# Will this change to a Trainium2 kernel pass its check?

The kernel runs 3 model parts in a row (opt, t5dec, granited) on the 8 cores of one Trainium2 chip. It is written with Tile and Bass and kept as a source tree under src/, which a build step joins into one file. The check builds it, runs it in the instruction-level simulator with the race detector on, and compares the outputs with a reference. The source before the change passes.

## The change

~~~diff
--- a/src/common/vectors.py
+++ b/src/common/vectors.py
@@ -1,10 +1,10 @@
 from src.common.consts import boot, const
 from src.common.kit import BF16, F32, G, J, P
 class ByFeature:
-    def __init__(self, kit, vectors):
-        self.kit, self.count = kit, {name: v.shape[0] for name, v in vectors.items()}
+    def __init__(self, kit, name, vectors, ring):
+        self.kit, self.name, self.count = kit, name, {name: v.shape[0] for name, v in vectors.items()}
         self.rows = J * sum(self.count.values())
-        self.raw = kit.arena.tile("row", [self.rows, 4 * P], BF16, 1)
+        self.raw = kit.arena.place(f"raw_{name}", kit.arena.plan[ring][0], [self.rows, 4 * P], BF16)
         at = 0
         for name, v in vectors.items():
             n = J * self.count[name]
@@ -16,7 +16,7 @@
         cols = self.raw[:].rearrange("n (p g) -> n g p", g=G)
         for g in range(G):
             kit.nc.tensor.transpose(ps[:, g * rows : (g + 1) * rows], cols[:, g, :], kit.ident[:rows, :rows])
-        out = const(kit, "v_features", [P, rows // J, J * G], F32)
+        out = const(kit, f"v_{self.name}", [P, rows // J, J * G], F32)
         kit.nc.vector.tensor_copy(out=out[:].rearrange("p n (j g) -> p (n j) g", g=G), in_=ps[:, : G * rows].rearrange("p (g n) -> p n g", g=G))
         at, parts = 0, {}
         for name, n in self.count.items():
--- a/src/opt/chain.py
+++ b/src/opt/chain.py
@@ -8,18 +8,21 @@
 from src.opt.config import CHUNKS, EPS, LAYERS, SCALE
 class Opt:
     def __init__(self, kit):
-        self.kit, self.xs, self.v, self.done, self.result = kit, None, None, Counter(), {}
+        self.kit, self.xs, self.v, self.done, self.result = kit, None, {}, Counter(), {}
         self.stage = Counter()
         self.hids = Permits(2)
     def own_tokens(self):
-        yield from self.kit.stream.need("optxown")
+        yield from self.kit.stream.need("optown")
         yield lambda: self.done[0, "projected"] > 0
         self.xs = intake.own_tokens(self.kit)
     def take_vectors(self, v):
-        kit, self.v = self.kit, v
+        kit = self.kit
+        self.v |= v
+        if "b_q" not in v:
+            return
         b = const(kit, "o_bq8", [P, LAYERS, 2], F32)
         kit.nc.vector.tensor_scalar(out=b[:], in0=v["b_q"], scalar1=SCALE, scalar2=None, op0=ALU.mult)
-        v["b_q"] = b
+        self.v["b_q"] = b
     def passed(self, l, *names):
         for n in names:
             self.done[l, n] += 1
@@ -45,7 +48,7 @@
             if l:
                 h = yield from self.normed(c, l, "g_a", "b_a")
             else:
-                h = yield from intake.normed(kit, c, lambda: self.v and (self.v["g_a"][:, 0, :], self.v["b_a"][:, 0, :]))
+                h = yield from intake.normed(kit, c, lambda: (self.v["g_a"][:, 0, :], self.v["b_a"][:, 0, :]))
             yield lambda: l == 0 or done[l - 1, "attended"] == CHUNKS
             if c == 0:
                 self.cache = attention.Cache(kit)
--- a/src/opt/intake.py
+++ b/src/opt/intake.py
@@ -5,10 +5,10 @@
 from src.common.weave import Soon
 from src.opt.config import CHUNKS, EPS
 OWN = CHUNKS * CHUNK.n
-STAGED = [("row", 0), ("t_ck", 0), ("t_cv", 0)]
+STAGED = ("t_ck", "t_cv", "row")
+WARM = 36
 def rows(kit, c):
-    ring, k = STAGED[c]
-    tile = kit.arena.place(f"x_rows{c}", kit.arena.plan[ring][k], [P, D], BF16)
+    tile = kit.arena.place(f"x_rows{c}", kit.arena.plan[STAGED[c]][0], [P, D], BF16)
     src = kit.ins["opt_x"][c * P : (c + 1) * P, :]
     kit.stream.fill(tile, [(tile[:, a : a + D // 2], src[:, a : a + D // 2]) for a in (0, D // 2)])
     return tile
@@ -16,14 +16,10 @@
     raw = kit.arena.place("x_raw", kit.arena.plan["o_hid"][0], [OWN, D], BF16)
     x, pid = kit.ins["opt_x"], kit.nc.sync.partition_id()
     spans = [(0, FIRST, 0), (FIRST, CHUNK.n - FIRST, CORES * FIRST)] + [(c * CHUNK.n, CHUNK.n, c * P) for c in (1, 2)]
-    for at, own, first in spans:
-        kit.nc.sync.dma_start(out=raw[at : at + own, :], in_=x[bass.ds(pid * own + first, own), :])
+    kit.stream.fill(raw, [(raw[at : at + own, :], x[bass.ds(pid * own + first, own), :]) for at, own, first in spans])
     return raw
-def plan(kit, *names):
-    for n in names:
-        kit.stream.plan(f"optx{n}", 0, lambda n=n: own_rows(kit) if n == "own" else rows(kit, n))
 def own_tokens(kit):
-    raw, ps, out = kit.stream.get("optxown"), kit.arena.turn(), []
+    raw, ps, out = kit.stream.get("optown"), kit.arena.turn(), []
     for k, cols in enumerate(by_feature(raw[:])):
         kit.flip(ps[:, k * OWN : (k + 1) * OWN], cols)
     turned = ps[:, : 16 * OWN].rearrange("p (k c i) -> p c k i", c=CHUNKS, i=CHUNK.n)
@@ -32,13 +28,18 @@
         kit.nc.vector.tensor_copy(out=CHUNK.grid(x[:]), in_=turned[:, c])
         out.append(x)
     return out
+def warm(kit):
+    acc = kit.arena.acc()
+    for n in range(WARM):
+        kit.nc.tensor.matmul(acc[:, :P], lhsT=kit.ident[:], rhs=kit.ident[:], start=True, stop=True)
 def normed(kit, c, gain_bias):
     nc, out = kit.nc, kit.boxes.full(c)
     yield from kit.stream.need(f"optx{c}")
     x = kit.stream.get(f"optx{c}")
     norm.rows(kit, x[:], EPS)
     yield Soon(5.5)
-    yield lambda: gain_bias() is not None
+    if not c:
+        warm(kit)
     gain, bias = gain_bias()
     order, cols, slots = kit.ident if c else kit.order_0, by_feature(x[:]), CHUNK.slots(out)
     for first in range(0, len(cols), 4):
--- a/src/opt/weights.py
+++ b/src/opt/weights.py
@@ -1,17 +1,18 @@
 from src.common import vectors
 from src.common.kit import G, J, P
-def features(kit):
-    return {n: kit.ins["opt_" + n] for n in ("g_a", "b_a", "b_o", "g_m", "b_m", "b_down")}
+FIRST_VECTORS = ("g_a", "b_a")
+def features(kit, first):
+    return {n: kit.ins["opt_" + n] for n in (FIRST_VECTORS if first else ("b_o", "g_m", "b_m", "b_down"))}
 def biases(kit):
-    i = kit.ins
-    rows = [i["opt_" + n].rearrange("l (a p) -> (l a) p", p=P) for n in ("b_q", "b_k", "b_v")]
-    parts = [vectors.interleaved(kit, "b_up", i["opt_b_up"]), vectors.transposed(kit, "b_qkv", rows)]
-    yield [next(p) for p in parts]
-    up, cols = [next(p) for p in parts]
-    v = {"b_up": up}
-    for n, name in enumerate(("b_q", "b_k", "b_v")):
-        v[name] = cols[:, 4 * n : 4 * n + 4].rearrange("p (l a) -> p l a", a=2)
-    yield v
+    rows = [kit.ins["opt_" + n].rearrange("l (a p) -> (l a) p", p=P) for n in ("b_q", "b_k", "b_v")]
+    part = vectors.transposed(kit, "b_qkv", rows)
+    yield next(part)
+    cols = next(part)
+    yield {n: cols[:, 4 * a : 4 * a + 4].rearrange("p (l a) -> p l a", a=2) for a, n in enumerate(("b_q", "b_k", "b_v"))}
+def hidden_biases(kit):
+    part = vectors.interleaved(kit, "b_up", kit.ins["opt_b_up"])
+    yield next(part)
+    yield {"b_up": next(part)}
 def by_feature(w):
     return w.rearrange("(j p g) n -> p j (g n)", j=J, g=G)
 def square(kit, w):
--- a/src/schedule.py
+++ b/src/schedule.py
@@ -37,7 +37,7 @@
     def __init__(self, kit):
         self.kit = kit
         consts.identity(kit)
-        self.features = ByFeature(kit, opt_weights.features(kit) | t5_weights.features(kit))
+        self.features = ByFeature(kit, "first", opt_weights.features(kit, True), "x_out")
         self.biases = opt_weights.biases(kit)
         next(self.biases)
         consts.make(kit)
@@ -46,11 +46,13 @@
         self.loads()
     def loads(self):
         kit = self.kit
-        intake.plan(kit, 0)
+        rows = [lambda c=c: kit.stream.plan(f"optx{c}", 0, lambda: intake.rows(kit, c)) for c in range(3)]
+        rows[0]()
         opt_weights.plan_attention(kit, 0, "vk")
-        intake.plan(kit, "own", 1)
+        rows[1]()
         opt_weights.plan_attention(kit, 0, "q")
-        intake.plan(kit, 2)
+        kit.stream.plan("optown", 0, lambda: intake.own_rows(kit))
+        rows[2]()
         opt_weights.plan_attention(kit, 0, "o")
         opt_weights.plan_up(kit, 0)
         kit.stream.plan("slower", 0, kit.stream.slower)
@@ -73,13 +75,19 @@
         for c in (1, 2):
             w.add(lambda c=c: CHUNKS + self.opt.stage[c], self.opt.chain(c))
         w.add(LATE, self.turn_vectors())
-        w.add(LATE, self.opt.own_tokens())
+        w.add(CHUNKS - 1, self.opt.own_tokens())
         w.add(LATE, self.outputs())
         w.run()
     def turn_vectors(self):
-        self.vectors = self.features.turn()
-        yield
-        self.opt.take_vectors(self.vectors | next(self.biases))
+        kit = self.kit
+        yield 1.9
+        self.opt.take_vectors(self.features.turn() | next(self.biases))
+        features = ByFeature(kit, "features", opt_weights.features(kit, False) | t5_weights.features(kit), "x_out")
+        biases = opt_weights.hidden_biases(kit)
+        next(biases)
+        yield 12.0
+        self.vectors = features.turn()
+        self.opt.take_vectors(self.vectors | next(biases))
     def prepare(self):
         kit = self.kit
         yield lambda: self.opt.done[0, "projected"] == 3
~~~

## Review

The change moves vector rows onto the ring of x_out and splits the bias loads. This read asks how the arena places tiles at explicit addresses.

~~~text
$ cat -n src/common/arena.py | sed -n '1,29p'
1	from concourse import bass
2	from src.common.kit import BF16, F32, P
3	BANK = 2048
4	ACC, SCORE, TURN = (0, 1, 2), (3, 5), (7,)
5	class Arena:
6	    def __init__(self, kit, stack, plan):
7	        tc = kit.tc
8	        self.sbuf = stack.enter_context(tc.tile_pool(name="arena", bufs=1))
9	        self.psum = stack.enter_context(tc.tile_pool(name="banks", bufs=1, space=bass.MemoryType.PSUM))
10	        self.plan, self.count = plan, {}
11	    def next(self, ring, slots):
12	        n = self.count[ring] = self.count.get(ring, -1) + 1
13	        return n % slots
14	    def place(self, name, offset, shape, dtype):
15	        return self.sbuf.tile(list(shape), dtype, name=name, tag=name, offset=offset)
16	    def tile(self, ring, shape, dtype, k=None):
17	        offsets = self.plan[ring]
18	        if k is None:
19	            k = self.next(ring, len(offsets))
20	        return self.place(f"{ring}{k}", offsets[k], shape, dtype)
21	    def banks(self, kind, banks, shape, dtype, k=None):
22	        k = banks[self.next(kind, len(banks)) if k is None else k]
23	        return self.psum.tile(list(shape), dtype, name=f"{kind}{k}", tag=f"{kind}{k}", offset=k * BANK)
24	    def acc(self):
25	        return self.banks("acc", ACC, [P, 512], F32)
26	    def score(self, k):
27	        return self.banks("sc", SCORE, [P, 2, 512], F32, k)
28	    def turn(self):
29	        return self.banks("tp", TURN, [P, 1024], BF16)
~~~

own_rows now goes through the stream's fill. This read asks how a planned fill is issued, on which DMA queue, how need and get consume it, and whether an entry may be asked for out of plan order.

~~~text
$ cat -n src/common/stream.py | sed -n '1,74p'
1	import math
2	from src.common.kit import BF16, P
3	SLOT = 4096
4	PARTS = 4
5	class Stream:
6	    def __init__(self, kit):
7	        self.kit = kit
8	        self.offsets = kit.arena.plan["w"]
9	        self.open, self.held, self.views, self.tiles, self.due = list(range(len(self.offsets))), {}, {}, {}, {}
10	        self.lanes = [kit.tc.alloc_semaphore(f"lane{n}") for n in range(3)]
11	        self.loads, self.clock, self.queue = 0, 0.0, []
12	        self.run, self.pace = 512, 3.6
13	        self.stores, self.finished = [], False
14	    def plan(self, name, slots, load):
15	        self.queue.append((name, slots, load))
16	    def slower(self):
17	        self.lanes, self.run, self.pace = self.lanes[:2], 256, 4.8
18	    def loader(self):
19	        while self.queue:
20	            name, slots, load = self.queue.pop(0)
21	            if slots:
22	                yield lambda: len(self.open) >= slots
23	            self.name, self.tiles[name] = name, []
24	            self.views[name] = load()
25	            self.due[name] = self.clock
26	            yield
27	        self.finished = True
28	        for out, box in self.stores:
29	            self.kit.nc.sync.dma_start(out=out, in_=box)
30	    def store(self, out, box):
31	        if self.finished:
32	            self.kit.nc.sync.dma_start(out=out, in_=box)
33	        else:
34	            self.stores.append((out, box))
35	    def need(self, *names):
36	        yield lambda: all(n in self.views for n in names)
37	        yield max(0.0, max(self.due[n] for n in names) - self.kit.weaver.now)
38	    def get(self, name):
39	        return self.views[name]
40	    def free(self, *names):
41	        for n in names:
42	            self.open += self.held.pop(n)
43	            del self.views[n]
44	    def extend(self, offsets):
45	        self.open += range(len(self.offsets), len(self.offsets) + len(offsets))
46	        self.offsets = self.offsets + offsets
47	    def slot(self):
48	        k = self.open.pop(0)
49	        self.held.setdefault(self.name, []).append(k)
50	        self.tiles[self.name].append(self.kit.arena.place(f"w{k}", self.offsets[k], [P, SLOT], BF16))
51	        return self.tiles[self.name][-1]
52	    def fill(self, tile, moves):
53	        sync = self.kit.nc.sync
54	        lane = self.lanes[self.loads % len(self.lanes)]
55	        self.loads += 1
56	        size = sum(math.prod(src.shape) for _, src in moves) / (P * SLOT)
57	        self.clock = max(self.clock, self.kit.weaver.now) + self.pace * size
58	        with self.kit.tc.tile_critical(name=f"load{self.loads}", done={(lane, 16 * len(moves)): [tile]}):
59	            for out, src in moves:
60	                sync.dma_start(out=out, in_=src).then_inc(lane, 16)
61	    def flat(self, src):
62	        n, tile = src.shape[1], self.slot()
63	        ways = max(1, min(4, n // self.run))
64	        runs = [t.rearrange("p (r n) -> p r n", n=n if ways == 1 else self.run) for t in (tile[:, :n], src)]
65	        self.fill(tile, [[r[:, a::ways, :] for r in runs] for a in range(ways)])
66	        return tile[:, :n]
67	    def blocks(self, src):
68	        _, a, n = src.shape
69	        tile = self.slot()
70	        view = tile[:, : a * n].rearrange("p (a n) -> p a n", n=n)
71	        runs = [(at, min(at + self.run, n)) for at in range(0, n, self.run)]
72	        step = a if len(runs) > 1 else -(-a // PARTS)
73	        self.fill(tile, [[t[:, b : b + step, at:end] for t in (view, src)] for at, end in runs for b in range(0, a, step)])
74	        return view
~~~

stream.py shows that fill wraps its moves in a critical section counted on lanes. schedule.py is the file where the change adds yields of 1.9 and 12.0. This read asks in what order the constructor, the loads and the woven chains are set up.

~~~text
$ cat -n src/schedule.py | sed -n '1,80p'
1	from contextlib import ExitStack
2	from concourse import mybir
3	from src.common import collect, consts
4	from src.common.arena import Arena
5	from src.common.exchange import Exchange
6	from src.common.groups import CHUNK, FIRST
7	from src.common.kit import CORES, TABLES, P, Kit
8	from src.common.mailbox import Mailboxes
9	from src.common.pipeline import Pipeline
10	from src.common.stream import Stream
11	from src.common.vectors import ByFeature
12	from src.common.weave import Permits, Weaver
13	from src.granited import weights as granite_weights
14	from src.granited.layer import Granite
15	from src.layout import plan
16	from src.opt import intake
17	from src.opt import weights as opt_weights
18	from src.opt.chain import Opt
19	from src.t5dec import weights as t5_weights
20	from src.t5dec.layer import Layer as T5
21	SENDS = 60
22	E = mybir.EngineType
23	BY_HAND = {E.PE, E.Activation, E.DVE, E.Pool}
24	LOADS, CRITICAL, CHUNKS, SOURCE, KEYS, LATE = 0, 1, 10, 15, 16, 20
25	def run(tc, ins, outs):
26	    kit = Kit(tc, ins, outs)
27	    with ExitStack() as stack:
28	        kit.arena = Arena(kit, stack, plan())
29	        kit.boxes = Mailboxes(kit)
30	        kit.exchange = Exchange(kit, stack, kit.boxes.all, SENDS)
31	        kit.weaver, kit.stream, kit.pipeline = Weaver(kit), Stream(kit), Pipeline(kit)
32	        kit.rows, kit.scores = Permits(len(kit.arena.plan["row"])), Permits(2)
33	        stack.enter_context(tc.manual_schedule(engines=BY_HAND))
34	        kit.nc.scalar.preload_act_table_set(TABLES)
35	        Program(kit).run()
36	class Program:
37	    def __init__(self, kit):
38	        self.kit = kit
39	        consts.identity(kit)
40	        self.features = ByFeature(kit, opt_weights.features(kit) | t5_weights.features(kit))
41	        self.biases = opt_weights.biases(kit)
42	        next(self.biases)
43	        consts.make(kit)
44	        consts.masks(kit)
45	        self.opt = Opt(kit)
46	        self.loads()
47	    def loads(self):
48	        kit = self.kit
49	        intake.plan(kit, 0)
50	        opt_weights.plan_attention(kit, 0, "vk")
51	        intake.plan(kit, "own", 1)
52	        opt_weights.plan_attention(kit, 0, "q")
53	        intake.plan(kit, 2)
54	        opt_weights.plan_attention(kit, 0, "o")
55	        opt_weights.plan_up(kit, 0)
56	        kit.stream.plan("slower", 0, kit.stream.slower)
57	        t5_weights.plan_source_weights(kit)
58	        t5_weights.plan_source(kit, 0)
59	        opt_weights.plan_down(kit, 0)
60	        opt_weights.plan_attention(kit, 1, "vkqo")
61	        t5_weights.plan_source(kit, 1)
62	        opt_weights.plan_up(kit, 1)
63	        opt_weights.plan_down(kit, 1)
64	        for q in (2, 3):
65	            t5_weights.plan_source(kit, q)
66	        t5_weights.plan_layer(kit)
67	        granite_weights.plan(kit)
68	    def run(self):
69	        kit, w = self.kit, self.kit.weaver
70	        w.add(LOADS, kit.stream.loader())
71	        w.add(CRITICAL, self.critical())
72	        w.add(SOURCE, self.prepare())
73	        for c in (1, 2):
74	            w.add(lambda c=c: CHUNKS + self.opt.stage[c], self.opt.chain(c))
75	        w.add(LATE, self.turn_vectors())
76	        w.add(LATE, self.opt.own_tokens())
77	        w.add(LATE, self.outputs())
78	        w.run()
79	    def turn_vectors(self):
80	        self.vectors = self.features.turn()
~~~

schedule.py imports the weaver from src.common.weave. This read asks what the weaver does with a yielded float, a Soon and a callable, and how the priority number passed to add picks the next chain.

~~~text
$ cat -n src/common/weave.py | sed -n '1,40p'
1	class Soon(float):
2	    pass
3	class Task:
4	    def __init__(self, gen, rank):
5	        self.gen, self.rank, self.ready, self.cond, self.soon = gen, rank, 0.0, None, False
6	    def runnable(self):
7	        return self.cond is None or self.cond()
8	class Weaver:
9	    def __init__(self, kit):
10	        self.kit, self.now, self.tasks = kit, 0.0, []
11	    def add(self, rank, gen):
12	        task = Task(gen, rank if callable(rank) else lambda: rank)
13	        task.ready = self.now
14	        self.tasks.append(task)
15	    def pick(self):
16	        able = [t for t in self.tasks if t.runnable()]
17	        assert able, f"at {self.now:.0f} us every task waits for another"
18	        self.now = max(self.now, min(t.ready for t in able))
19	        return min((t for t in able if t.ready <= self.now), key=lambda t: (not t.soon, t.rank()))
20	    def run(self):
21	        while self.tasks:
22	            task = self.pick()
23	            before = self.kit.pe
24	            try:
25	                item = next(task.gen)
26	            except StopIteration:
27	                self.tasks.remove(task)
28	                item = None
29	            self.now += self.kit.pe - before
30	            task.soon = isinstance(item, Soon)
31	            task.cond, task.ready = (item, self.now) if callable(item) else (None, self.now + (item or 0.0))
32	class Permits:
33	    def __init__(self, n):
34	        self.open = list(range(n))
35	    def free(self):
36	        return bool(self.open)
37	    def take(self):
38	        return self.open.pop(0)
39	    def give(self, k):
40	        self.open.append(k)
~~~

The weaver treats numbers as delays in its own clock, and schedule.py shows Opt.chain for chunks 1 and 2 ranked by stage. This read asks where chain.py reads self.v, and whether each read waits until its vector is present.

~~~text
$ cat -n src/opt/chain.py | sed -n '1,74p'
1	from collections import Counter
2	from src.common import norm, residual
3	from src.common.consts import const
4	from src.common.groups import CHUNK
5	from src.common.kit import ALU, BF16, F32, P
6	from src.common.weave import Permits
7	from src.opt import attention, ffn, intake, weights
8	from src.opt.config import CHUNKS, EPS, LAYERS, SCALE
9	class Opt:
10	    def __init__(self, kit):
11	        self.kit, self.xs, self.v, self.done, self.result = kit, None, None, Counter(), {}
12	        self.stage = Counter()
13	        self.hids = Permits(2)
14	    def own_tokens(self):
15	        yield from self.kit.stream.need("optxown")
16	        yield lambda: self.done[0, "projected"] > 0
17	        self.xs = intake.own_tokens(self.kit)
18	    def take_vectors(self, v):
19	        kit, self.v = self.kit, v
20	        b = const(kit, "o_bq8", [P, LAYERS, 2], F32)
21	        kit.nc.vector.tensor_scalar(out=b[:], in0=v["b_q"], scalar1=SCALE, scalar2=None, op0=ALU.mult)
22	        v["b_q"] = b
23	    def passed(self, l, *names):
24	        for n in names:
25	            self.done[l, n] += 1
26	            if self.done[l, n] == CHUNKS:
27	                self.kit.stream.free(f"opt{l}{n}")
28	    def normed(self, c, l, gain, bias):
29	        h = self.kit.arena.tile("h_own", [P, CHUNK.width], BF16, c)
30	        pair = lambda: (self.v[gain][:, l, :], self.v[bias][:, l, :])
31	        yield from norm.layer_norm(self.kit, CHUNK, self.xs[c][:], pair, EPS, h[:], c)
32	        return (yield from residual.share(self.kit, CHUNK, h, c))
33	    def added(self, c, l, step, bias, m, name):
34	        kit, tiles = self.kit, range(m.shape[1])
35	        yield lambda: self.xs is not None
36	        new = residual.own(kit, CHUNK, 2 * c + step)
37	        residual.add_bias(kit, CHUNK, self.xs[c], self.v[bias][:, l, :], new)
38	        reads = [m, *kit.stream.tiles[name]]
39	        rows = yield from residual.send_sums(kit, CHUNK, [m[:, a, :] for a in tiles], kit.stream.get(name), reads, c)
40	        self.stage[c] += 1
41	        self.xs[c] = residual.fold(kit, CHUNK, rows, new, new)
42	    def chain(self, c):
43	        kit, s, done = self.kit, self.kit.stream, self.done
44	        for l in range(LAYERS):
45	            if l:
46	                h = yield from self.normed(c, l, "g_a", "b_a")
47	            else:
48	                h = yield from intake.normed(kit, c, lambda: self.v and (self.v["g_a"][:, 0, :], self.v["b_a"][:, 0, :]))
49	            yield lambda: l == 0 or done[l - 1, "attended"] == CHUNKS
50	            if c == 0:
51	                self.cache = attention.Cache(kit)
52	            names = [f"opt{l}{n}" for n in "qkv"]
53	            yield from s.need(*names)
54	            bias = {n: self.v[n][:, l, :] for n in ("b_q", "b_k", "b_v")}
55	            q = yield from attention.project(kit, h, c, [s.get(n) for n in names], bias, self.cache)
56	            done[l, "projected"] += 1
57	            self.passed(l, *"qkv")
58	            yield lambda: done[l, "projected"] > c
59	            mix = yield from attention.mix(kit, q, c, self.cache)
60	            done[l, "attended"] += 1
61	            yield from s.need(f"opt{l}o")
62	            yield from self.added(c, l, 1, "b_o", mix, f"opt{l}o")
63	            self.passed(l, "o")
64	            h = yield from self.normed(c, l, "g_m", "b_m")
65	            yield from s.need(f"opt{l}up")
66	            yield self.hids.free
67	            slot = self.hids.take()
68	            hid = yield from ffn.hidden(kit, h, s.get(f"opt{l}up"), self.v["b_up"][:, l, :], slot)
69	            self.passed(l, "up")
70	            yield from s.need(f"opt{l}down")
71	            yield from self.added(c, l, 0, "b_down", hid, f"opt{l}down")
72	            self.hids.give(slot)
73	            self.passed(l, "down")
74	        self.result[c] = self.xs[c]
~~~

The change shows intake.py only in pieces. Hazard named: t_ck, t_cv and row now carry other tiles. This read asks for the whole file: what is done with the rows, and which PSUM banks are taken.

~~~text
$ cat -n src/opt/intake.py | sed -n '1,56p'
1	from concourse import bass
2	from src.common import norm, residual
3	from src.common.groups import CHUNK, FIRST
4	from src.common.kit import ACT, ALU, BF16, CORES, D, P, by_feature
5	from src.common.weave import Soon
6	from src.opt.config import CHUNKS, EPS
7	OWN = CHUNKS * CHUNK.n
8	STAGED = [("row", 0), ("t_ck", 0), ("t_cv", 0)]
9	def rows(kit, c):
10	    ring, k = STAGED[c]
11	    tile = kit.arena.place(f"x_rows{c}", kit.arena.plan[ring][k], [P, D], BF16)
12	    src = kit.ins["opt_x"][c * P : (c + 1) * P, :]
13	    kit.stream.fill(tile, [(tile[:, a : a + D // 2], src[:, a : a + D // 2]) for a in (0, D // 2)])
14	    return tile
15	def own_rows(kit):
16	    raw = kit.arena.place("x_raw", kit.arena.plan["o_hid"][0], [OWN, D], BF16)
17	    x, pid = kit.ins["opt_x"], kit.nc.sync.partition_id()
18	    spans = [(0, FIRST, 0), (FIRST, CHUNK.n - FIRST, CORES * FIRST)] + [(c * CHUNK.n, CHUNK.n, c * P) for c in (1, 2)]
19	    for at, own, first in spans:
20	        kit.nc.sync.dma_start(out=raw[at : at + own, :], in_=x[bass.ds(pid * own + first, own), :])
21	    return raw
22	def plan(kit, *names):
23	    for n in names:
24	        kit.stream.plan(f"optx{n}", 0, lambda n=n: own_rows(kit) if n == "own" else rows(kit, n))
25	def own_tokens(kit):
26	    raw, ps, out = kit.stream.get("optxown"), kit.arena.turn(), []
27	    for k, cols in enumerate(by_feature(raw[:])):
28	        kit.flip(ps[:, k * OWN : (k + 1) * OWN], cols)
29	    turned = ps[:, : 16 * OWN].rearrange("p (k c i) -> p c k i", c=CHUNKS, i=CHUNK.n)
30	    for c in range(CHUNKS):
31	        x = residual.own(kit, CHUNK, 2 * c)
32	        kit.nc.vector.tensor_copy(out=CHUNK.grid(x[:]), in_=turned[:, c])
33	        out.append(x)
34	    return out
35	def normed(kit, c, gain_bias):
36	    nc, out = kit.nc, kit.boxes.full(c)
37	    yield from kit.stream.need(f"optx{c}")
38	    x = kit.stream.get(f"optx{c}")
39	    norm.rows(kit, x[:], EPS)
40	    yield Soon(5.5)
41	    yield lambda: gain_bias() is not None
42	    gain, bias = gain_bias()
43	    order, cols, slots = kit.ident if c else kit.order_0, by_feature(x[:]), CHUNK.slots(out)
44	    for first in range(0, len(cols), 4):
45	        acc, tiles = kit.arena.acc(), range(first, first + 4)
46	        parts = [acc[:, (k - first) * P : (k - first + 1) * P] for k in tiles]
47	        for k, part in zip(tiles, parts):
48	            kit.mm(part, cols[k], order[:])
49	        for k, part in zip(tiles, parts):
50	            g, b = gain[:, k : k + 1], bias[:, k : k + 1]
51	            if first % 8:
52	                nc.scalar.activation(out=slots[k], in_=CHUNK.tokens(part), func=ACT.Identity, scale=g, bias=b)
53	            else:
54	                nc.vector.tensor_scalar(out=slots[k], in0=CHUNK.tokens(part), scalar1=g, scalar2=b, op0=ALU.mult, op1=ALU.add)
55	    yield Soon(1.0)
56	    return out
~~~

Hazard: x_rows2 now lies in row slot 0 while chunk 0 may already send sums, which chain.py line 39 does through residual.send_sums. This read asks who picks the slot and when.

~~~text
$ cat -n src/common/residual.py | sed -n '1,36p'
1	from src.common.exchange import ROWS
2	from src.common.kit import ALU, BF16, F32, P, by_feature
3	from src.common.weave import Soon
4	SCATTER = 11.0
5	GATHER = 14.0
6	def send_sums(kit, grp, m, w, reads, c=0):
7	    arena = kit.arena
8	    yield kit.rows.free
9	    k = kit.rows.take()
10	    y = arena.tile("row", [grp.total, 2048], BF16, k)
11	    for n in range(4):
12	        cols = slice(n * 512, (n + 1) * 512)
13	        kit.pipeline.bank([(a, b[:, cols]) for a, b in zip(m, w)], y[:, cols], y, reads)
14	        if n < 3:
15	            yield Soon(0.0)
16	    rows = kit.boxes.rows(c)
17	    kit.exchange.scatter(rows, y[:], ROWS)
18	    kit.rows.give(k)
19	    yield Soon(SCATTER)
20	    return rows
21	def share(kit, grp, h, c=0):
22	    full = kit.boxes.full(c)
23	    kit.exchange.gather(full, h[:])
24	    yield GATHER
25	    return full
26	def fold(kit, grp, rows, x, new):
27	    ps = kit.arena.acc()
28	    for a, cols in enumerate(by_feature(rows)):
29	        kit.mm(ps[:, a * grp.n : (a + 1) * grp.n], cols, kit.pick[:])
30	    kit.nc.vector.tensor_tensor(out=new[:], in0=ps[:, : grp.width], in1=x[:], op=ALU.add)
31	    return new
32	def own(kit, grp, k):
33	    return kit.arena.tile(f"x_own_{grp.name}", [P, grp.width], F32, k)
34	def add_bias(kit, grp, x, bias, out):
35	    kit.nc.vector.tensor_tensor(out=grp.grid(out[:]), in0=grp.grid(x[:]), in1=grp.over_i(bias), op=ALU.add)
36	    return out
~~~

send_sums takes the first open row permit. Hazard: does chunk 0 reach send_sums before chunk 2 has read x_rows2 in row slot 0? This read asks where project and mix yield.

~~~text
$ cat -n src/opt/attention.py | sed -n '1,41p'
1	from src.common.attend import attend
2	from src.common.groups import CHUNK
3	from src.common.kit import ACT, ALU, BF16, P
4	from src.common.project import feature_major
5	from src.opt.config import COLS, SCALE
6	class Cache:
7	    def __init__(self, kit):
8	        self.k = kit.arena.tile("o_k", [P, 2, 384], BF16)
9	        self.v = kit.arena.tile("o_v", [P, 3, COLS], BF16)
10	def project(kit, h, c, w, bias, cache):
11	    nc, arena = kit.nc, kit.arena
12	    slots = CHUNK.slots(h)
13	    q = arena.tile("q", [P, 2, P], BF16, c)
14	    vt = arena.tile("o_vt", [P, 2, P], BF16, c)
15	    for name, mat in zip("vkq", (w[2], w[1], w[0])):
16	        acc = arena.acc()
17	        parts = [acc[:, a * P : (a + 1) * P] for a in range(2)]
18	        for a, part in enumerate(parts):
19	            feature_major(kit, CHUNK.tokens(part), mat, a * P, slots)
20	        for a, part in enumerate(parts):
21	            b = bias["b_" + name][:, a : a + 1]
22	            if name == "v":
23	                nc.vector.tensor_scalar(out=vt[:, a, :], in0=part, scalar1=b, scalar2=None, op0=ALU.add)
24	            else:
25	                out, scale = (q[:, a, :], SCALE) if name == "q" else (cache.k[:, a, c * P : (c + 1) * P], 1.0)
26	                nc.scalar.activation(out=out, in_=part, func=ACT.Identity, scale=scale, bias=b)
27	        yield
28	    tp = arena.turn()
29	    for a in range(2):
30	        kit.flip(tp[:, a * P : (a + 1) * P], vt[:, a, :])
31	    kit.evac(cache.v[:, c, :], tp[:, :COLS])
32	    yield 0.5
33	    return q
34	def mix(kit, q, c, cache):
35	    out = kit.arena.tile("mix", [P, 2, P], BF16, c)
36	    value = lambda j, head: cache.v[:, j, 64 * head : 64 * head + 64]
37	    yield kit.scores.free
38	    permit = kit.scores.take()
39	    yield from attend(kit, permit, q, cache.k, value, c + 1, kit.causal if c else kit.causal_0, out)
40	    kit.scores.give(permit)
41	    return out
~~~

attention.mix draws on attend in common. This read asks where the scores in attend.py yield and for how long, since that gives chunk 2 time to run.

~~~text
$ cat -n src/common/attend.py | sed -n '1,39p'
1	from src.common import softmax
2	from src.common.kit import BF16, P
3	from src.common.weave import Soon
4	def half(par):
5	    return slice(64 * par, 64 * par + 64)
6	def attend(kit, permit, q, k, v, blocks, mask, out):
7	    arena, keys = kit.arena, P * blocks
8	    probs, turned = [None] * 2, [None] * 2
9	    def scores(pair):
10	        s = arena.score(permit)
11	        for par in range(2):
12	            rows = half(par)
13	            kit.mm(s[:, par, :keys], q[rows, pair, :], k[rows, pair, :keys], True, False)
14	            for n in range(2):
15	                kit.mm(s[:, par, keys - P : keys], kit.half[n][rows, :], mask[n][rows, :], False, n == 1)
16	        probs[pair] = arena.tile("a_prob", [P, 2, 384], BF16, 2 * permit + pair)
17	        softmax.heads(kit, s[:, :, :keys], probs[pair][:, :, :keys])
18	    scores(0)
19	    yield Soon(2.2 + 0.6 * blocks)
20	    for pair in range(2):
21	        if not pair:
22	            scores(1)
23	        tp = arena.turn()
24	        for par in range(2):
25	            for j in range(blocks):
26	                at = (par * blocks + j) * P
27	                kit.flip(tp[:, at : at + P], probs[pair][:, par, j * P : j * P + P])
28	        turned[pair] = arena.tile("a_turned", [P, 768], BF16, 2 * permit + pair)
29	        kit.evac(turned[pair][:, : 2 * keys], tp[:, : 2 * keys])
30	        yield Soon(2.2 + 0.6 * blocks if not pair else 0.8 + 0.4 * blocks)
31	    mix = arena.acc()
32	    mixed = mix[:, : 2 * P].rearrange("p (a t) -> p a t", a=2)
33	    for pair in range(2):
34	        for par in range(2):
35	            for j in range(blocks):
36	                at = (par * blocks + j) * P
37	                kit.mm(mixed[half(par), pair, :], v(j, 2 * pair + par), turned[pair][:, at : at + P], j == 0, j == blocks - 1)
38	    kit.evac(out[:], mixed)
39	    yield 0.7
~~~

attend.py yields Soon(2.8) for one block, and chunk 1 sits ahead of chunk 2 at rank 10. By the weaver rules read, chunk 0 may take row slot 0 shortly before chunk 2 multiplies x_rows2. This read asks when pipeline.bank emits its matmuls and the write into y.

~~~text
$ cat -n src/common/pipeline.py | sed -n '1,18p'
1	class Pipeline:
2	    def __init__(self, kit):
3	        self.kit, self.sections = kit, 0
4	        self.full, *self.empty = (kit.tc.alloc_semaphore(f"pipe_{n}") for n in ("full", "act", "dve"))
5	    def bank(self, terms, view, out, reads):
6	        kit, nc, turn = self.kit, self.kit.nc, self.sections % 2
7	        acc, empty = kit.arena.acc(), self.empty[turn]
8	        self.sections += 1
9	        with kit.tc.tile_critical(name=f"bank{self.sections}", done={(self.full, 1): reads, (empty, 1): [acc, out]}):
10	            for a, (l, r) in enumerate(terms):
11	                last = kit.mm(acc[:], l, r, a == 0, a == len(terms) - 1)
12	            last.then_inc(self.full, 1)
13	            if turn:
14	                nc.vector.wait_ge(self.full, 1)
15	                nc.vector.tensor_copy(out=view, in_=acc[:]).then_inc(empty, 1)
16	            else:
17	                nc.scalar.wait_ge(self.full, 1)
18	                nc.scalar.copy(out=view, in_=acc[:]).then_inc(empty, 1)
~~~

pipeline.bank writes y inside a critical section whose done covers acc and out. If row slot 0 is placed again before the last read of x_rows2, the outcome turns on how Tile treats overlapping offsets. This search asks which lines on Tile describe a tile placed at an offset that is read after another tile took its bytes.

~~~text
$ grep -rnE '(same bytes|placed tile|offset=N|at an offset|later tile|older tile|earlier tile|DeadlockError|waits for each other|still in use)' docs
(library or docs, not printed)
~~~

The docs search pointed to programming-models/02-tile.md lines 48 to 62 on hand-placed tiles. This read asks what happens when an older tile is still read after a newer tile on its bytes was first written in program order.

~~~text
$ cat -n docs/trainium-docs/programming-models/02-tile.md | sed -n '44,68p'
(library or docs, not printed)
~~~

02-tile.md says a first write waits for the last use of earlier tiles on its bytes. By the rules of weave.py, chunk 0 takes row slot 0 at 34.9333.

## Verdict

1. The change moves x_rows2 from t_cv to row slot 0. Before, that slot held x_rows0, which chunk 0 itself reads before its send_sums. Now residual.py lines 8 to 10 ask only for a permit; the first is 0, and intake takes none.
2. Vectors: first part at 1.9, used at 7.3; second at 13.9, before added.
3. Clock (weave.py lines 15 to 31): chunk 0 projects from 14.4. Chunk 1 precedes chunk 2 at rank 10 and projects until 29.72. Only then does chunk 2 run norm.rows; Soon(5.5) (intake.py line 40) gives 35.22.
4. Chunk 0 resumes attend twice, and then its 0.7 ends. Chunk 1 scores until 34.9333. Chunk 0 then finds opt0o due (20.475) and xs set (24.8609), and places row0. Soon(0.0) at rank 1 keeps all four banks ahead of chunk 2.
5. 02-tile.md line 48: the first write of y waits for the last use of x_rows2, which is chunk 2's matmuls. On PE these follow the bank matmuls. This is a cycle.
6. Lane order in fill and the unread acc of warm were not closed; they weigh less. The margin of 0.29 makes deadlock likely.

Forecast: deadlock.

## The check

~~~text
tile_stack_opt_t5dec_granited.py: 44 modules, 1749 lines
E   concourse.bass_interp.DeadlockException: Deadlock detected!
E   Tile w2_1093 (needed by I-7346, InstRemoteWaitInc from src/common/stream.py:58) is waiting for a slot of tag 'w2' (without tag= or offset=, a tile's tag is its name) of pool 'arena' (bufs=1); all of that tag's slots are held by w2_197.
E   Tile w1_1101 (needed by I-7351, InstRemoteWaitInc from src/common/stream.py:58) is waiting for a slot of tag 'w1' (without tag= or offset=, a tile's tag is its name) of pool 'arena' (bufs=1); all of that tag's slots are held by w1_185.
E   Tile w0_1109 (needed by I-7356, InstRemoteWaitInc from src/common/stream.py:58) is waiting for a slot of tag 'w0' (without tag= or offset=, a tile's tag is its name) of pool 'arena' (bufs=1); all of that tag's slots are held by w0_179.
E   Tile w10_1554 (needed by I-7401, InstRemoteWaitInc from src/common/stream.py:58) is waiting for a slot of tag 'w10' (without tag= or offset=, a tile's tag is its name) of pool 'arena' (bufs=1); all of that tag's slots are held by w10_275.
E   Tile w3_1651 (needed by I-7458, InstRemoteWaitInc from src/common/stream.py:58) is waiting for a slot of tag 'w3' (without tag= or offset=, a tile's tag is its name) of pool 'arena' (bufs=1); all of that tag's slots are held by w3_219.
E   Tile w4_2092 (needed by I-7515, InstRemoteWaitInc from src/common/stream.py:58) is waiting for a slot of tag 'w4' (without tag= or offset=, a tile's tag is its name) of pool 'arena' (bufs=1); all of that tag's slots are held by w4_227.
E   Tile w5_2104 (needed by I-7520, InstRemoteWaitInc from src/common/stream.py:58) is waiting for a slot of tag 'w5' (without tag= or offset=, a tile's tag is its name) of pool 'arena' (bufs=1); all of that tag's slots are held by w5_235.
E   Tile w6_2486 (needed by I-7577, InstRemoteWaitInc from src/common/stream.py:58) is waiting for a slot of tag 'w6' (without tag= or offset=, a tile's tag is its name) of pool 'arena' (bufs=1); all of that tag's slots are held by w6_243.
E   Tile w7_2494 (needed by I-7582, InstRemoteWaitInc from src/common/stream.py:58) is waiting for a slot of tag 'w7' (without tag= or offset=, a tile's tag is its name) of pool 'arena' (bufs=1); all of that tag's slots are held by w7_251.
E   Tile w11_2502 (needed by I-7587, InstRemoteWaitInc from src/common/stream.py:58) is waiting for a slot of tag 'w11' (without tag= or offset=, a tile's tag is its name) of pool 'arena' (bufs=1); all of that tag's slots are held by w11_1077.
E   Tile w12_2510 (needed by I-7592, InstRemoteWaitInc from src/common/stream.py:58) is waiting for a slot of tag 'w12' (without tag= or offset=, a tile's tag is its name) of pool 'arena' (bufs=1); all of that tag's slots are held by w12_1085.
E   Tile w8_4707 (needed by I-8013, InstRemoteWaitInc from src/common/stream.py:58) is waiting for a slot of tag 'w8' (without tag= or offset=, a tile's tag is its name) of pool 'arena' (bufs=1); all of that tag's slots are held by w8_259.
E   Tile row0_809 (needed by I-7259, InstRemoteWaitInc from src/common/pipeline.py:9) is waiting for a slot of tag 'row0' (without tag= or offset=, a tile's tag is its name) of pool 'arena' (bufs=1); live tiles on the bytes of that tag's free slots: x_rows2_213.
E   If the tiles on a line above must be live at the same time, raise bufs= for their tag or give some of them another tag.
E   If tiles on the same bytes must be live at the same time, give one of them other bytes, for example with offset= or a larger ring window.
Core 0 deadlocked waiting for tile slot w2_1093 (space=SB, bytes=1048576, tag=Some("w2_arena_95")) in I-7346
Core 0 deadlocked waiting for tile slot w1_1101 (space=SB, bytes=1048576, tag=Some("w1_arena_95")) in I-7351
Core 0 deadlocked waiting for tile slot w0_1109 (space=SB, bytes=1048576, tag=Some("w0_arena_95")) in I-7356
Core 0 deadlocked waiting for tile slot w10_1554 (space=SB, bytes=1048576, tag=Some("w10_arena_95")) in I-7401
Core 0 deadlocked waiting for tile slot w3_1651 (space=SB, bytes=1048576, tag=Some("w3_arena_95")) in I-7458
Core 0 deadlocked waiting for tile slot w4_2092 (space=SB, bytes=1048576, tag=Some("w4_arena_95")) in I-7515
Core 0 deadlocked waiting for tile slot w5_2104 (space=SB, bytes=1048576, tag=Some("w5_arena_95")) in I-7520
Core 0 deadlocked waiting for tile slot w6_2486 (space=SB, bytes=1048576, tag=Some("w6_arena_95")) in I-7577
Core 0 deadlocked waiting for tile slot w7_2494 (space=SB, bytes=1048576, tag=Some("w7_arena_95")) in I-7582
Core 0 deadlocked waiting for tile slot w11_2502 (space=SB, bytes=1048576, tag=Some("w11_arena_95")) in I-7587
Core 0 deadlocked waiting for tile slot w12_2510 (space=SB, bytes=1048576, tag=Some("w12_arena_95")) in I-7592
Core 0 deadlocked waiting for tile slot w8_4707 (space=SB, bytes=1048576, tag=Some("w8_arena_95")) in I-8013
Core 0 deadlocked waiting for tile slot row0_809 (space=SB, bytes=524288, tag=Some("row0_arena_95")) in I-7259
(cores stuck: [0]; every core's waits and its program are in check.log)
1 failed
~~~

## Finding the cause

The check stopped in the build as a deadlock, and its row0_809 line names x_rows2_213 as the live tile on the bytes. This run asks whether staging chunk 0 in row again, with chunk 2 in t_cv, clears the cycle.

The message for row0_809 says that the tile needed by I-7259 (pipeline.py line 9) waits because x_rows2_213 is live on its bytes; the w tiles likely queue behind that stall. The change set this off by writing STAGED = ("t_ck", "t_cv", "row") in intake.py, which puts x_rows2 on row slot 0. residual.py lines 8 to 10 give chunk 0 that slot as the first permit. On the weaver's clock this comes at 34.9333, before chunk 2's matmuls on x_rows2, ready at 35.2200. The first write of y therefore waits for reads that PE reaches after the bank matmuls. Chunk 0 itself read its rows at 7.3, so staging x_rows0 there is safe.

~~~diff
--- a/src/opt/intake.py
+++ b/src/opt/intake.py
@@ -5,7 +5,7 @@
 from src.common.weave import Soon
 from src.opt.config import CHUNKS, EPS
 OWN = CHUNKS * CHUNK.n
-STAGED = ("t_ck", "t_cv", "row")
+STAGED = ("row", "t_ck", "t_cv")
 WARM = 36
 def rows(kit, c):
     tile = kit.arena.place(f"x_rows{c}", kit.arena.plan[STAGED[c]][0], [P, D], BF16)
~~~

The kernel likely passes: x_rows0 in row slot 0 is read by chunk 0 before its own send_sums, and x_rows2 in t_cv is read before prepare builds the T5 memory. A remaining risk is the lane order of the fills, which was not closed.

~~~text
tile_stack_opt_t5dec_granited.py: 44 modules, 1749 lines
Relative error of output 0 in the simulator: 5.108e-03
Relative error of output 1 in the simulator: 6.655e-03
Relative error of output 2 in the simulator: 7.549e-03
1 passed
~~~

## Why

In the changed intake.py, STAGED put x_rows2 on row slot 0, the slot that chunk 0's send_sums takes with the first permit. Lines 8 to 10 of residual.py ask for an open permit and do not wait for chunk 2's matmuls on x_rows2, which the weaver emits later. Tile's scheduler refused the kernel at the build: row0_809, needed at pipeline.py line 9, waited while x_rows2_213 was live on its bytes. Setting STAGED to ("row", "t_ck", "t_cv") made the check pass. That edit moved all three x_rows tiles, and the part of PE order is worked out from the source, not isolated by a run.

In these runs the build failed with chunk 2's rows staged in row slot 0, and held with chunk 0's, which chunk 0's chain reads before its own send_sums.

Read before the verdict: src/common/arena.py:1-29, src/common/stream.py:1-74, src/schedule.py:1-80, src/common/weave.py:1-40, src/opt/chain.py:1-74, src/opt/intake.py:1-56, src/common/residual.py:1-36, src/opt/attention.py:1-41, src/common/attend.py:1-39, src/common/pipeline.py:1-18, docs/trainium-docs/programming-models/02-tile.md:44-68.
